# Will this change to a Trainium2 kernel pass its check?

The kernel runs 3 model parts in a row (falcon, hunyuan, whisper) on the 8 cores of one Trainium2 chip. It is written with Tile and Bass and kept as a source tree under src/, which a build step joins into one file. The check builds it, runs it in the instruction-level simulator with the race detector on, and compares the outputs with a reference. The source before the change passes.

## The change

~~~diff
--- a/src/common/ffn.py
+++ b/src/common/ffn.py
@@ -25,6 +25,7 @@
         for r in range(8):
             nc.tensor.matmul(ps[rows, 128 * j:128 * j + 128], recv[:, r, j, :], env.consts.ident[:],
                              start=False, stop=j == count - 1 and r == 7)
+        yield pe_us(8 * 128)
     return ps[rows, :]
 def total_few(env, recv, bias, n, span, banks):
     nc, count = env.nc, recv.shape[2]
@@ -93,8 +94,8 @@
         for j in range(0, count, 4):
             k = min(4, count - j)
             c = slice(128 * (m0 + j), 128 * (m0 + j + k))
-            close(total(env, recv[:, :, j:j + k, :], self.bias[:, c], rows, sum_banks[(j // 4) % len(sum_banks)]), c)
-            yield pe_us(8 * k * 128)
+            ps = yield from total(env, recv[:, :, j:j + k, :], self.bias[:, c], rows, sum_banks[(j // 4) % len(sum_banks)])
+            close(ps, c)
 def until_sent(gen):
     for us in gen:
         if us == SENT:
--- a/src/falcon/stages.py
+++ b/src/falcon/stages.py
@@ -146,7 +146,7 @@
         at = [self.slots.take(ffn.SLOT) for _ in range(ffn.SENDS + ffn.RECVS)]
         self.down = ffn.Down(env, self.b_down, self.x1, self.y, self.hid_x, self.hid_y, self.hid_b, at[:ffn.SENDS], at[ffn.SENDS:])
         first = self.down.first((0, 1, 2, 3), (4, 5))
-        self.later = self.down.later((6, 7), (6, 7))
+        self.later = self.down.later((6, 7), (7,))
         env.filler.add(self.later_products())
         run(first)
     def later_products(self):
--- a/src/hunyuan/self_attn.py
+++ b/src/hunyuan/self_attn.py
@@ -20,7 +20,7 @@
             for c in range(2):
                 nc.tensor.matmul(ps[:, c, 0:HALF], q[:, head, 128 * i:128 * i + 128], k[:, head, HALF * c:HALF * c + HALF], start=True, stop=True)
             nc.vector.reduce_max(low[:, i:i + 1], ps[:, :, 0:HALF], axis=AX.XY)
-            env.filler.warm(0.27)
+            env.fill(0.5)
             yield 0.4
         split_max(env, low[:], self.pad[head], M_ROW)
     def max_rows(self, head, turn_bank):
--- a/src/hunyuan/stages.py
+++ b/src/hunyuan/stages.py
@@ -75,7 +75,6 @@
         att.max_rows(1, 6)
         close(0)
         run(att.head(1, (0, 2), (4, 5)))
-        env.fill(0.5)
         close(1)
         env.filler.finish()
         flat, mix_t = mix[:].rearrange("p r h e -> p (r h e)"), env.tile("h_mixt", [128, KD, OWN], BF, self.map.exps[1].start)
~~~

## Review

The diff changes total and Sums.run in src/common/ffn.py, where the sum now yields after each column block, and in src/falcon/stages.py the banks passed to later, whose sums take bank 7 alone. This look opens src/common/ffn.py from its top. Which function takes the sum banks, and which matmuls, starts and stops share one bank?

~~~text
$ cat -n src/common/ffn.py | sed -n '1,80p'
1	from contextlib import nullcontext
2	from src.common.order import pe_us
3	from src.common.types import ACTF, BF, F32
4	from src.common.vectors import add_row
5	SENT = 0.0
6	PAUSE = 1e3
7	def up(env, weight, kd, h, cores, m, hid, bias, bank):
8	    nc, t = env.nc, h.shape[3]
9	    n = cores.stop - cores.start
10	    ps = env.bank("up_ps", [128, n, t], F32, bank)
11	    for k in range(kd):
12	        nc.tensor.matmul(ps[:], weight(k), h[:, cores, k, :], start=k == 0, stop=k == kd - 1)
13	    last = nc.scalar.activation(hid[:, m, :], ps[:].rearrange("p r t -> p (r t)"), ACTF.Gelu_apprx_tanh, bias=bias)
14	    return pe_us(kd * n * t), last
15	def down(env, weight, mh, hid, bank):
16	    ps = env.bank("dn_ps", [128, hid.shape[2]], F32, bank)
17	    for m in range(mh):
18	        env.nc.tensor.matmul(ps[:], weight(m), hid[:, m, :], start=m == 0, stop=m == mh - 1)
19	    return ps
20	def total(env, recv, bias, rows, bank):
21	    nc, count, n = env.nc, recv.shape[2], rows.stop - rows.start
22	    ps = env.bank("sum_ps", [128, 128 * count], F32, bank)
23	    add_row(env, ps[rows, :], bias, n)
24	    for j in range(count):
25	        for r in range(8):
26	            nc.tensor.matmul(ps[rows, 128 * j:128 * j + 128], recv[:, r, j, :], env.consts.ident[:],
27	                             start=False, stop=j == count - 1 and r == 7)
28	    return ps[rows, :]
29	def total_few(env, recv, bias, n, span, banks):
30	    nc, count = env.nc, recv.shape[2]
31	    ps = env.bank("few_ps", [128, count, n], F32, banks[0])
32	    for r in range(8):
33	        nc.tensor.matmul(ps[:], env.consts.ident[:], recv[:, r, :, :], start=r == 0, stop=r == 7)
34	    sums = env.tile("few_sums", [128, count, n], F32, span)
35	    nc.vector.tensor_copy(sums[:], ps[:])
36	    blocks = []
37	    for i, j0 in enumerate(range(0, count, 4)):
38	        k = min(4, count - j0)
39	        out = env.bank("few_out", [n, 128 * k], F32, banks[i])
40	        add_row(env, out[:], bias[:, 128 * j0:128 * (j0 + k)], n)
41	        for j in range(k):
42	            nc.tensor.matmul(out[:, 128 * j:128 * j + 128], sums[:, j0 + j, :], env.consts.ident32[:], start=False, stop=j == k - 1)
43	        blocks.append(out[:])
44	    return blocks
45	class Sums:
46	    def __init__(self, env, weight, mh, bias, send_at, recv_at):
47	        self.env, self.weight, self.mh, self.bias = env, weight, mh, bias
48	        self.send_at, self.recv_at, self.n = send_at, recv_at, 0
49	        self.few = None
50	        self.dense = ()
51	    def pipelined(self, pieces, m0, count, send, banks):
52	        env, groups = self.env, [(j, piece) for j in range(count) for piece in pieces]
53	        def steps(i):
54	            j, (hid, _, _) = groups[i]
55	            c = slice(128 * (m0 + j), 128 * (m0 + j) + 128)
56	            return [(self.weight(m, c), hid[:, m, :]) for m in range(self.mh)]
57	        def out(i, ps):
58	            return ps[:, 0:groups[i][1][0].shape[2]]
59	        def evacuate(i, ps):
60	            j, (_, place, view) = groups[i]
61	            return env.evac.copy(place(send, j), view(out(i, ps)), only=engine(i))
62	        def engine(i):
63	            return ("act", "dve")[(i // len(pieces) + i) % 2]
64	        wide = max(hid.shape[2] for hid, _, _ in pieces)
65	        env.pipeline.run("dn_ps", len(groups), [128, wide], banks, steps, evacuate, self.dense, [send], engine, out)
66	    def run(self, pieces, m0, count, rows, close, banks, sum_banks, stream=None, early=False):
67	        env, t, n = self.env, rows.stop - rows.start, 0
68	        send = env.tile("send", [128, 8, count, t], BF, self.send_at[self.n % len(self.send_at)])
69	        recv = env.tile("recv", [128, 8, count, t], BF, self.recv_at[self.n % len(self.recv_at)])
70	        flat = "p r j t -> p r (j t)"
71	        to = recv[:].rearrange(flat)
72	        self.n += 1
73	        with env.exchange.open(to, stream=stream) if early else nullcontext() as ex:
74	            if self.dense:
75	                self.pipelined(pieces, m0, count, send, banks)
76	            for j in range(0 if self.dense else count):
77	                c = slice(128 * (m0 + j), 128 * (m0 + j) + 128)
78	                for hid, place, view in pieces:
79	                    ps = down(env, lambda m: self.weight(m, c), self.mh, hid, banks[n % len(banks)])
80	                    n += 1
~~~

In src/common/ffn.py total opens sum_ps, adds the bias row and issues eight matmuls per column block, and total_few is separate; its callers were not shown beyond line 80. This look reads the rest of the file, where the second hunk lies. Who drives the generator that now yields inside total?

~~~text
$ cat -n src/common/ffn.py | sed -n '80,159p'
80	                    n += 1
81	                    env.evac.copy(place(send, j), view(ps[:]))
82	                    yield pe_us(self.mh * hid.shape[2])
83	            if early:
84	                ex.all_to_all(send[:].rearrange(flat))
85	        if not early:
86	            env.exchange.all_to_all(to, send[:].rearrange(flat), stream=stream)
87	        yield SENT
88	        if t < 32 and count > 8:
89	            for i, ps in enumerate(total_few(env, recv, self.bias, t, self.few, sum_banks)):
90	                close(ps, slice(128 * (m0 + 4 * i), 128 * (m0 + min(count, 4 * i + 4))))
91	            yield 3.0
92	            return
93	        for j in range(0, count, 4):
94	            k = min(4, count - j)
95	            c = slice(128 * (m0 + j), 128 * (m0 + j + k))
96	            close(total(env, recv[:, :, j:j + k, :], self.bias[:, c], rows, sum_banks[(j // 4) % len(sum_banks)]), c)
97	            yield pe_us(8 * k * 128)
98	def until_sent(gen):
99	    for us in gen:
100	        if us == SENT:
101	            return
102	        yield us
103	def lagged(gens, lag, before_last=None, done=lambda i: None, pause=False):
104	    waiting = []
105	    for i, gen in enumerate(gens):
106	        yield from until_sent(gen)
107	        waiting.append((i, gen))
108	        if len(waiting) > lag:
109	            first, gen = waiting.pop(0)
110	            yield from gen
111	            done(first)
112	    for i, gen in waiting:
113	        if before_last and i == len(gens) - 1:
114	            before_last()
115	        if pause and i == len(gens) - 1:
116	            yield PAUSE
117	        yield from gen
118	        done(i)
~~~

Lines 66-97 show Sums.run is a generator whose sums are taken after SENT, and lagged at lines 103-118 drives runs in turn; Down and its banks were not shown there. With the yield now inside total, close comes after the last yield. Which places call total, Sums, Down, later or lagged, and which pass sum banks?

~~~text
$ grep -rnE 'total\(|Sums|\.Down|def (first|later)|\.later|lagged|sum_banks|until_sent|PAUSE|SENT' src
src/hunyuan/close.py:2:from src.common.ffn import until_sent
src/hunyuan/close.py:46:        run(until_sent(down))
src/hunyuan/ffn.py:31:    def down(self, bias, chunks, recvs, span, banks, sum_banks, stream=None, early=False, done=lambda i: None):
src/hunyuan/ffn.py:36:        sums = ffn.Sums(env, lambda m, c: env.stream.take(f"h_wdn{m // 2 * 2}")[:, m % 2, c], MH, bias, send_at, recv_at)
src/hunyuan/ffn.py:43:        gens = [sums.run(self.pieces, m0, count, slice(0, n), close, banks, sum_banks, stream, early) for m0, count in chunks]
src/hunyuan/ffn.py:44:        return gens[0] if len(gens) == 1 else ffn.lagged(gens, len(recv_at) - 1, done=done, pause=True)
src/common/stream.py:52:    def first(self, tile, src):
src/common/ffn.py:5:SENT = 0.0
src/common/ffn.py:6:PAUSE = 1e3
src/common/ffn.py:20:def total(env, recv, bias, rows, bank):
src/common/ffn.py:45:class Sums:
src/common/ffn.py:66:    def run(self, pieces, m0, count, rows, close, banks, sum_banks, stream=None, early=False):
src/common/ffn.py:87:        yield SENT
src/common/ffn.py:89:            for i, ps in enumerate(total_few(env, recv, self.bias, t, self.few, sum_banks)):
src/common/ffn.py:96:            close(total(env, recv[:, :, j:j + k, :], self.bias[:, c], rows, sum_banks[(j // 4) % len(sum_banks)]), c)
src/common/ffn.py:98:def until_sent(gen):
src/common/ffn.py:100:        if us == SENT:
src/common/ffn.py:103:def lagged(gens, lag, before_last=None, done=lambda i: None, pause=False):
src/common/ffn.py:106:        yield from until_sent(gen)
src/common/ffn.py:116:            yield PAUSE
src/falcon/stages.py:147:        self.down = ffn.Down(env, self.b_down, self.x1, self.y, self.hid_x, self.hid_y, self.hid_b, at[:ffn.SENDS], at[ffn.SENDS:])
src/falcon/stages.py:149:        self.later = self.down.later((6, 7), (6, 7))
src/falcon/stages.py:150:        env.filler.add(self.later_products())
src/falcon/stages.py:152:    def later_products(self):
src/falcon/stages.py:153:        yield from self.later.products()
src/falcon/stages.py:156:        run(self.later.sums(slice(0, 2)))
src/falcon/stages.py:159:        yield from self.later.sums(slice(2, 4))
src/falcon/ffn.py:2:from src.common.ffn import lagged, until_sent
src/falcon/ffn.py:24:        self.sums = ffn.Sums(env, lambda m, c: env.stream.take(f"f_wdn{m // 2 * 2}")[:, m % 2, c], MH, b_down, send_at, recv_at)
src/falcon/ffn.py:31:    def first(self, *how):
src/falcon/ffn.py:37:        yield from lagged(gens, 2, before_last)
src/falcon/ffn.py:38:    def later(self, *how):
src/falcon/ffn.py:47:            yield from until_sent(gen)
~~~

The preceding reads left open who drives the run that holds a half-summed bank across a yield. The second file of the diff, src/falcon/stages.py, builds Down and changes the banks of its later part. Which steps run the later products?

~~~text
$ cat -n src/falcon/stages.py | sed -n '110,185p'
110	        env, plan = self.env, self.plan
111	        self.x1 = env.tile("f_x1", [128, D], F32, plan.att.end - D * 4)
112	        loads = plan_loads(env.ins)
113	        self.last_down = loads[-1]
114	        self.norm = Norm2(env, self.own, self.x1, self.gain, self.bias, plan.small, plan.rest.start + 4096)
115	        mix.project(env, self.all_mix, self.b_o, self.norm, (0, 1, 2, 3))
116	        env.stream.side(loads[KD // 4 - 1], plan.rest.start + 75008)
117	        self.norm.finish()
118	        env.fill(2.5)
119	    def send(self):
120	        env = self.env
121	        span = self.plan.rest.again()
122	        self.hid_x = env.tile("f_hidx", [128, MH, 512], BF, span)
123	        self.hid_y = env.tile("f_hidy", [128, MH, 256], BF, span)
124	        self.hid_b = env.tile("f_hidb", [128, MH, 256], BF, span)
125	        self.slots = span.again_from()
126	        self.alls = [env.tile("f_h2all", [128, 8, KD, PIECE], BF, span) for _ in range(4)]
127	        mine = Span(self.plan.rest.start + 70912, 4096)
128	        self.norm.send(0, self.alls[0], mine, 4)
129	        env.stream.hold(self.alls[0][:])
130	        env.stream.done(*[f"f_wo1{r}" for r in range(8)], last=f"f_wup{KD - 8}")
131	        for q in range(1, 4):
132	            self.norm.send(q, self.alls[q], mine, 4 + q % 2)
133	        env.stream.hold(self.alls[3][:])
134	        env.stream.side(self.last_down, self.plan.rest.start + 62464)
135	        env.stream.pump()
136	        env.fill(3.5)
137	    def up(self, between):
138	        env = self.env
139	        for q, (hid, first) in enumerate(((self.hid_x, 0), (self.hid_x, 256), (self.hid_y, 0), (self.hid_b, 0))):
140	            between.get(q, lambda: None)()
141	            ffn.up(env, (self.cols_tile, self.cols["b_up"]), self.alls[q], hid, first, (0, 1, 2, 3))
142	        env.stream.done(*[f"f_wup{k}" for k in range(0, KD - 4, 4)])
143	    def down_first(self, hand_over):
144	        env = self.env
145	        self.y = env.tile("f_y", [128, D], BF, hand_over)
146	        at = [self.slots.take(ffn.SLOT) for _ in range(ffn.SENDS + ffn.RECVS)]
147	        self.down = ffn.Down(env, self.b_down, self.x1, self.y, self.hid_x, self.hid_y, self.hid_b, at[:ffn.SENDS], at[ffn.SENDS:])
148	        first = self.down.first((0, 1, 2, 3), (4, 5))
149	        self.later = self.down.later((6, 7), (6, 7))
150	        env.filler.add(self.later_products())
151	        run(first)
152	    def later_products(self):
153	        yield from self.later.products()
154	        self.env.stream.done(*[f"f_wdn{m}" for m in range(0, MH - 2, 2)])
155	    def sum_columns(self):
156	        run(self.later.sums(slice(0, 2)))
157	    def close(self):
158	        env = self.env
159	        yield from self.later.sums(slice(2, 4))
160	        self.every = env.nc.dram_tensor("falcon_every", [8, 128, D], BF, addr_space="Shared")
161	        env.exchange.gather(self.every[:, :, :], self.y[:], "R p f -> S R p f", "late")
162	    def store(self):
163	        for block in BLOCKS:
164	            dst, src = rows_in_order(self.env.outs[0], self.every, *block, slice(0, D))
165	            self.env.nc.sync.dma_start(out=dst, in_=src)
~~~

Lines 148-159 show first uses product banks 0-3 with sums 4-5, later uses products 6-7 with sums 6-7 before the change, and close() yields from later.sums. The calls to Down point to src/falcon/ffn.py. How do products() and sums() there step the generators, and in what order do the runs finish?

~~~text
$ cat -n src/falcon/ffn.py | sed -n '1,60p'
1	from src.common import ffn
2	from src.common.ffn import lagged, until_sent
3	from src.common.owners import OWN2, REST
4	from src.common.types import ACTF, ALU
5	from src.falcon.config import KD, MH, NEXT_M, PIECE
6	FIRST = ((0, 3), (3, 3), (6, 3), (9, 2))
7	LATER = ((NEXT_M, 3), (NEXT_M + 3, 2))
8	SLOT, SENDS, RECVS = 3 * OWN2 * 8 * 2, 4, 4
9	def up(env, cols, h, hid_tile, first, banks):
10	    weights = [env.stream.take(f"f_wup{k}") for k in range(0, KD, 4)]
11	    tile, bias = cols
12	    hid = hid_tile[:, :, first:first + 8 * PIECE]
13	    def steps(m):
14	        return [(weights[k // 4][:, k % 4, 128 * m:128 * m + 128], h[:, :, k, :]) for k in range(KD)]
15	    def gelu(m, ps):
16	        return env.nc.scalar.activation(hid[:, m, :], ps[:].rearrange("p r t -> p (r t)"), ACTF.Gelu_apprx_tanh, bias=bias[:, m:m + 1])
17	    env.pipeline.run("f_up_ps", MH, [128, 8, PIECE], banks, steps, gelu, [h, *weights], [hid_tile, tile])
18	def piece(hid, at, q):
19	    return (hid, lambda send, j: send[:, :, j, at:at + PIECE * q].rearrange("p r (q t) -> p q r t", q=q),
20	            lambda ps: ps.rearrange("p (q r t) -> p q r t", q=q, t=PIECE))
21	class Down:
22	    def __init__(self, env, b_down, x1, y, hid_x, hid_y, hid_b, send_at, recv_at):
23	        self.env, self.x1, self.y = env, x1, y
24	        self.sums = ffn.Sums(env, lambda m, c: env.stream.take(f"f_wdn{m // 2 * 2}")[:, m % 2, c], MH, b_down, send_at, recv_at)
25	        self.reads = [hid_x, hid_y] + [env.stream.take(f"f_wdn{m}") for m in range(0, MH, 2)]
26	        self.next, self.rest = [piece(hid_x, 0, 2), piece(hid_y, 2 * PIECE, 1)], [piece(hid_b, 0, 1)]
27	    def run(self, pieces, m0, count, rows, *how, early=False):
28	        def close(ps, c):
29	            self.env.nc.vector.tensor_tensor(self.y[rows, c], ps, self.x1[rows, c], ALU.add)
30	        return self.sums.run(pieces, m0, count, rows, close, *how, early=early)
31	    def first(self, *how):
32	        self.sums.dense = self.reads
33	        gens = [self.run(self.next, m0, count, slice(0, OWN2), *how, early=True) for m0, count in FIRST]
34	        def before_last():
35	            self.sums.dense = ()
36	            self.env.fill(7.0)
37	        yield from lagged(gens, 2, before_last)
38	    def later(self, *how):
39	        gens = [self.run(self.next, m0, count, slice(0, OWN2), *how) for m0, count in LATER]
40	        gens += [self.run(self.rest, m0, 8, slice(OWN2, OWN2 + REST), *how) for m0 in (0, 8)]
41	        return Later(gens)
42	class Later:
43	    def __init__(self, gens):
44	        self.gens = gens
45	    def products(self):
46	        for gen in self.gens:
47	            yield from until_sent(gen)
48	    def sums(self, which):
49	        for gen in self.gens[which]:
50	            yield from gen
~~~

The stages file names close(), sum_columns() and down_first() but their callers were not shown, and the fourth and fifth hunks replace a filler.warm by env.fill and remove an env.fill(0.5). This look searches for these names across src/. Who steps the filler?

~~~text
$ grep -rnE 'sum_columns|\.close\(|down_first|filler|env\.fill\(|def (fill|warm|run|finish|bank)|def pe_us|spend|max_rows|def low' src
src/hunyuan/stages.py:51:                env.fill(3.0)
src/hunyuan/stages.py:55:                env.fill(2.0)
src/hunyuan/stages.py:57:        env.filler.finish()
src/hunyuan/stages.py:73:        att.max_rows(0, 6)
src/hunyuan/stages.py:75:        att.max_rows(1, 6)
src/hunyuan/stages.py:78:        env.fill(0.5)
src/hunyuan/stages.py:80:        env.filler.finish()
src/hunyuan/stages.py:83:        env.filler.warm(4.5)
src/hunyuan/stages.py:97:        env.filler.add(whisper.before((6, 7)))
src/hunyuan/stages.py:109:            env.filler.warm(1.0)
src/hunyuan/stages.py:116:        env.fill(2.0)
src/hunyuan/stages.py:121:            env.fill(1.5)
src/hunyuan/cross_kv.py:10:def run(env, mem, bias, gain, k_all, v_all, temp, banks):
src/hunyuan/cross_kv.py:30:    def finish():
src/hunyuan/close.py:23:        env.fill(5.0)
src/hunyuan/close.py:43:        env.fill(6.0)
src/hunyuan/close.py:47:        env.fill(4.5)
src/hunyuan/self_attn.py:1:from src.common.softmax import max_rows, split_max, weigh
src/hunyuan/self_attn.py:23:            env.filler.warm(0.27)
src/hunyuan/self_attn.py:26:    def max_rows(self, head, turn_bank):
src/hunyuan/self_attn.py:28:            max_rows(self.env, self.pad[head], slice(3 * c, 3 * c + 3), M_ROW, self.q[M_ROW:M_ROW + 2, head, HALF * c:HALF * c + HALF], turn_bank)
src/whisper/stages.py:42:    def run(self, x, y_at, more, quiet, close):
src/whisper/stages.py:53:        env.filler.finish()
src/whisper/stages.py:55:        env.filler.add(more)
src/whisper/stages.py:63:        env.fill(0.5)
src/whisper/stages.py:67:        env.fill(7.0)
src/whisper/stages.py:75:        env.fill(1.0)
src/whisper/stages.py:77:        env.fill(1.0)
src/whisper/stages.py:82:        env.fill(12.0)
src/whisper/cross_kv.py:16:def run(env, mems, b_cv, b_ck, k_t, v, mem_at, mem_t_at, banks):
src/whisper/cross.py:18:            env.fill(1.0)
src/whisper/cross.py:26:    env.fill(1.0)
src/whisper/ffn.py:5:def run(env, h, b_up, b_down, x, y, span, banks, between):
src/whisper/ffn.py:19:    env.fill(1.0)
src/schedule.py:19:def run(tc, ins, outs):
src/schedule.py:24:        env.exchange, env.evac, env.filler = Exchange(env), Evac(env), Fill(env)
src/schedule.py:34:    env.filler.add(hunyuan.before(sbuf_map.hall.again(), (6, 7)))
src/schedule.py:38:        env.filler.finish()
src/schedule.py:42:    falcon.down_first(sbuf_map.hand.again())
src/schedule.py:45:    env.fill(11.0)
(69 lines in all)
~~~

Later.products drives each generator to SENT and Later.sums resumes two runs each; src/schedule.py calls falcon.down_first at line 42 and fills at 45. This look reads src/schedule.py. Between which stages are sum_columns and close stepped?

~~~text
$ cat -n src/schedule.py | sed -n '17,64p'
17	from src.whisper.config import D as WD, T as WT
18	from src.whisper.stages import Whisper
19	def run(tc, ins, outs):
20	    pools = tc.sbuf_pool(name="sbuf", bufs=1), tc.psum_pool(name="psum", bufs=1)
21	    with pools[0] as sbuf, pools[1] as psum, tc.manual_schedule(engines={ENG.SP, ENG.PE, ENG.Pool}):
22	        env, sbuf_map = Env(tc, ins, outs, Arena(sbuf, psum)), SbufMap()
23	        env.consts = Consts(env, sbuf_map.const)
24	        env.exchange, env.evac, env.filler = Exchange(env), Evac(env), Fill(env)
25	        env.stream, env.pipeline = Stream(env, sbuf_map.ring), Pipeline(env)
26	        ffn = falcon_plan.ffn_loads(ins)
27	        env.stream.plan(falcon_plan.qkv_loads(ins) + falcon_plan.out_loads(ins) + ffn[:3] + ffn[4:-1])
28	        env.stream.plan(hunyuan_plan.loads(ins) + whisper_plan.loads(ins))
29	        layers(env, sbuf_map)
30	def layers(env, sbuf_map):
31	    falcon, hunyuan, whisper = Falcon(env, sbuf_map), Hunyuan(env, sbuf_map), Whisper(env, sbuf_map)
32	    falcon.projections()
33	    falcon.attention(hunyuan.fetch)
34	    env.filler.add(hunyuan.before(sbuf_map.hall.again(), (6, 7)))
35	    falcon.output()
36	    falcon.send()
37	    def send_before():
38	        env.filler.finish()
39	        hunyuan.send_before()
40	    falcon.up({1: send_before, 3: lambda: hunyuan.modulation(6)})
41	    hunyuan.make_room()
42	    falcon.down_first(sbuf_map.hand.again())
43	    whisper.fetch_vectors()
44	    hunyuan.attention_input(falcon.y[0:OWN, 0:D])
45	    env.fill(11.0)
46	    hunyuan.projections(falcon.sum_columns)
47	    env.filler.add(falcon.close())
48	    hunyuan.attention(whisper)
49	    hunyuan.cross_attention()
50	    whisper.fetch_rows()
51	    hunyuan.norm3()
52	    x_at = sbuf_map.hand.start + D * 2
53	    x = env.tile("w_x", [WT, WD], BF, x_at)
54	    more = hunyuan.feed_next(x[:])
55	    def close():
56	        env.filler.finish()
57	        hunyuan.store()
58	    whisper.run(x, x_at, more, falcon.store, close)
~~~

The fifth hunk removes env.fill(0.5) between att.head(1) and close(1), and the grep showed filler.finish() at line 80 of src/hunyuan/stages.py. This look reads that stage. Which banks, among them 6 and 7, do max_rows and head use while the filler still holds a generator?

~~~text
$ cat -n src/hunyuan/stages.py | sed -n '28,100p'
28	                yield lambda: ex.gather(mine[:], "R p k t -> S p k R t")
29	        norm_turn(env, mine, x, EPS, self.mod[1], self.mod[0], temp, "h_n1", (0, 1), 6.0, opened)
30	        env.stream.hold(self.h[:])
31	    def make_room(self):
32	        env, span = self.env, self.map.qkv.again()
33	        self.q, self.k = (env.tile(n, [128, MINE, T], BF, span) for n in ("h_q", "h_k"))
34	        self.v = env.tile("h_v", [128, TILES, MINE, V_W], BF, span)
35	        self.mix_at = span
36	        fill(env.nc.gpsimd, self.q[64:128, :, :], 0)
37	        fill(env.nc.gpsimd, self.k[64:128, :, :], 0)
38	        fill(env.nc.gpsimd, self.k[M_ROW:M_ROW + 2, :, :], 1)
39	        env.nc.gpsimd.memset(self.v[:, :, :, E:V_W], 1.0)
40	    def projections(self, between):
41	        env, q, k, v = self.env, self.q, self.k, self.v
42	        self.mix = env.tile("h_mix", [OWN, 8, MINE, E], BF, self.mix_at)
43	        project = qkv.Project(env, self.h, self.rows[0], (self.gain["qn"], self.gain["kn"]), q, k, v, self.map.exps)
44	        ps = project.multiply(0, (0, 1, 2, 3), 4)
45	        for pair in range(qkv.PAIRS):
46	            n = project.norm(pair, ps)
47	            if pair + 1 < qkv.PAIRS:
48	                ps = project.multiply(pair + 1, (0, 1, 2, 3), 4)
49	            else:
50	                env.stream.done("h_wqkv")
51	                env.fill(3.0)
52	            if pair == 0:
53	                between()
54	            else:
55	                env.fill(2.0)
56	            project.turn(pair, n, (5, 6))
57	        env.filler.finish()
58	        self.att = SelfAttention(env, q, k, v, self.map.pads.again(), self.map.exps)
59	    def attention(self, whisper):
60	        env, nc, att, mix, span = self.env, self.env.nc, self.att, self.mix, self.map.late_x.again()
61	        self.x1, self.xb_at = env.tile("h_x1", [OWN, D], F32, span), span.take(D * 2)
62	        self.xb = env.tile("h_xb", [OWN, D], BF, self.xb_at)
63	        b_cq, b_co = (row(env, f"h_b{n}", env.ins[f"hunyuan_b_{n}"], span) for n in ("cq", "co"))
64	        self.late_rows = b_cq, b_co, row(env, "h_bdown", env.ins["hunyuan_b_down"], self.map.b_down.again())
65	        def close(head):
66	            with env.exchange.open(mix[:, :, head, :]) as ex:
67	                run(att.pending)
68	                ex.all_to_all(att.rows[:, :, head, :])
69	        run(att.row_max(0, (0, 2)))
70	        second = att.row_max(1, (0,))
71	        for _ in range(3):
72	            next(second)
73	        att.max_rows(0, 6)
74	        merge(att.head(0, (2,), (4, 5)), second)
75	        att.max_rows(1, 6)
76	        close(0)
77	        run(att.head(1, (0, 2), (4, 5)))
78	        env.fill(0.5)
79	        close(1)
80	        env.filler.finish()
81	        flat, mix_t = mix[:].rearrange("p r h e -> p (r h e)"), env.tile("h_mixt", [128, KD, OWN], BF, self.map.exps[1].start)
82	        temp = env.tile("h_gated", [OWN, D], F32, self.map.exps[0].start)
83	        env.filler.warm(4.5)
84	        for i, (k0, count) in enumerate(((0, 4), (4, 4), (8, 3))):
85	            turn_all(env, mix_t[:, k0:k0 + count, :], flat[:, 128 * k0:], OWN, 128, count, (4 + i % 2,))
86	        def take(n, ps):
87	            at, width = BLOCKS3[n]
88	            c = slice(at, at + width)
89	            nc.vector.tensor_tensor(temp[:, c], ps, self.gates[0][:, c], ALU.mult)
90	            nc.vector.tensor_tensor(self.xb[:, c], temp[:, c], self.x[:, c], ALU.add)
91	            nc.gpsimd.tensor_tensor(self.x1[:, c], temp[:, c], self.x[:, c], ALU.add)
92	        names = [f"h_wo{k}" for k in range(KD)]
93	        cross.output(env, mix_t, lambda k: env.stream.take(names[k])[:, 0, :], self.rows[1], names, take, (0, 1, 2), f"h_wcq{KD - 1}")
94	        whisper.make_room()
95	        whisper.fetch()
96	        env.stream.pump()
97	        env.filler.add(whisper.before((6, 7)))
98	    def cross_attention(self):
99	        env, nc = self.env, self.env.nc
100	        span = self.map.cross.again()
~~~

The two bodies of the filler and of bank were not shown by the earlier list, which was cut at 40 lines. This look searches for their definitions. Where are class Fill, bank, pe_us and run defined?

~~~text
$ grep -rnE 'class Fill|def (fill|warm|add|finish|bank|pe_us|max_rows|split_max|add_row|run)\b' src/common
src/common/arena.py:31:    def bank(self, name, shape, dtype, bank):
src/common/order.py:5:def run(gen):
src/common/order.py:17:class Fill:
src/common/order.py:20:    def add(self, gen):
src/common/order.py:22:    def fill(self, us):
src/common/order.py:30:    def warm(self, us):
src/common/order.py:36:    def finish(self, count=None):
src/common/order.py:41:def pe_us(columns):
src/common/consts.py:4:def fill(engine, tile, value):
src/common/vectors.py:44:def add_row(env, ps, bias, rows, start=True, stop=False):
src/common/env.py:6:    def fill(self, us):
src/common/ffn.py:66:    def run(self, pieces, m0, count, rows, close, banks, sum_banks, stream=None, early=False):
src/common/exchange.py:25:    def run(self, moves, stream=None):
src/common/softmax.py:2:def split_max(env, low, pad, at):
src/common/softmax.py:6:def max_rows(env, pad, tiles, at, dst, bank):
src/common/pipeline.py:8:    def run(self, name, count, shape, banks, steps, evacuate, reads, writes, engine=lambda i: "act", out=lambda i, ps: ps[:]):
~~~

The definitions lie in src/common/order.py (run, Fill, pe_us) and arena.py line 31. Lines 47-80 of the schedule and stage put falcon.close in the filler during attention; max_rows takes bank 6 and falcon's later sums now bank 7. Hazards: a half-summed bank reused at a yield, and the gather issued inside an open exchange. How do fill, warm, merge and finish step the generator?

~~~text
$ cat -n src/common/order.py | sed -n '1,60p'
1	from collections import deque
2	from concourse import mybir
3	from src.common.types import F32
4	WARM_US, WARM_BANK = 0.133, 7
5	def run(gen):
6	    for _ in gen:
7	        pass
8	def merge(main, other, ahead=0):
9	    gens = [other] * ahead + [main]
10	    for g in gens:
11	        next(g, None)
12	    live = [main, other]
13	    while live:
14	        for g in list(live):
15	            if next(g, live) is live:
16	                live.remove(g)
17	class Fill:
18	    def __init__(self, env):
19	        self.env, self.queue = env, deque()
20	    def add(self, gen):
21	        self.queue.append(gen)
22	    def fill(self, us):
23	        while self.queue and us > 0:
24	            took = next(self.queue[0], None)
25	            if took is None:
26	                self.queue.popleft()
27	            else:
28	                us -= took
29	        self.warm(us)
30	    def warm(self, us):
31	        n = int(us / WARM_US)
32	        if n > 0:
33	            ps, zeros = self.env.bank("warm_ps", [128, 256], F32, WARM_BANK), self.env.consts.idle
34	            for _ in range(n):
35	                self.env.nc.tensor.matmul(ps[:], zeros[:, 0:128], zeros, start=True, stop=True)
36	    def finish(self, count=None):
37	        for _ in range(len(self.queue) if count is None else count):
38	            run(self.queue.popleft())
39	def behind(env, inst, other):
40	    env.tc.add_manual_dep(getattr(inst, "ins", inst), other.ins.name, mybir.DependencyInfo(mybir.DependencyClass.Sync, mybir.DependencyReason.DATA), reason="order")
41	def pe_us(columns):
42	    return columns / 1950.0
~~~

Under Fill.fill, warm issues matmuls only with time left after the queue; its bank is 7 (src/common/order.py line 4), the bank of the now split sum. A direct warm issued while that sum is open would open a tile on the same bank. Which places call warm directly, which banks does hunyuan pass to its down sums, and which lines name bank 6 or 7?

~~~text
$ grep -rnE '\.warm\(|WARM|[(, ][67],?\)|\.down\(|filler\.(add|finish|queue)|pending|def feed_next|yield from self\.ffn|async def|def (open|gather|all_to_all)\b|merge\(' src
src/hunyuan/stages.py:56:            project.turn(pair, n, (5, 6))
src/hunyuan/stages.py:57:        env.filler.finish()
src/hunyuan/stages.py:67:                run(att.pending)
src/hunyuan/stages.py:73:        att.max_rows(0, 6)
src/hunyuan/stages.py:74:        merge(att.head(0, (2,), (4, 5)), second)
src/hunyuan/stages.py:75:        att.max_rows(1, 6)
src/hunyuan/stages.py:80:        env.filler.finish()
src/hunyuan/stages.py:83:        env.filler.warm(4.5)
src/hunyuan/stages.py:97:        env.filler.add(whisper.before((6, 7)))
src/hunyuan/stages.py:109:            env.filler.warm(1.0)
src/hunyuan/close.py:17:        self.x_more = env.tile("h_x_more", [MORE, D], F32, self.map.late_x.start + D * 6)
src/hunyuan/close.py:37:    def feed_next(self, x):
src/hunyuan/close.py:45:        down = part.down(self.late_rows[2], ALL_CHUNKS, (span.sub(MH * 4 * NEXT * 8),), span, (0, 1, 2), (3, 4, 5), early=True)
src/hunyuan/close.py:62:        yield from self.more.up(self.b_up, 2, span, (6, 7), last=True)
src/hunyuan/close.py:63:        yield from self.more.down(self.late_rows[2], CHUNKS, (self.map.next.again(), self.map.w_up0.again()), span, (6, 7), (6, 7), "late", done=collect)
src/hunyuan/modulate.py:56:    return [cols[:, KD * j:KD * j + KD] for j in range(6)]
src/hunyuan/self_attn.py:23:            env.filler.warm(0.27)
src/hunyuan/self_attn.py:43:        self.pending = sums()
src/whisper/stages.py:53:        env.filler.finish()
src/whisper/stages.py:55:        env.filler.add(more)
src/whisper/ffn.py:36:        nc.tensor.matmul(ps[:], env.consts.ident[0:T, 0:T], recv[:, r, :], start=False, stop=r == 7)
src/schedule.py:34:    env.filler.add(hunyuan.before(sbuf_map.hall.again(), (6, 7)))
src/schedule.py:38:        env.filler.finish()
src/schedule.py:40:    falcon.up({1: send_before, 3: lambda: hunyuan.modulation(6)})
src/schedule.py:47:    env.filler.add(falcon.close())
src/schedule.py:56:        env.filler.finish()
src/common/order.py:4:WARM_US, WARM_BANK = 0.133, 7
src/common/order.py:8:def merge(main, other, ahead=0):
src/common/order.py:29:        self.warm(us)
src/common/order.py:31:        n = int(us / WARM_US)
src/common/order.py:33:            ps, zeros = self.env.bank("warm_ps", [128, 256], F32, WARM_BANK), self.env.consts.idle
src/common/ffn.py:27:                             start=False, stop=j == count - 1 and r == 7)
src/common/ffn.py:33:        nc.tensor.matmul(ps[:], env.consts.ident[:], recv[:, r, :, :], start=r == 0, stop=r == 7)
src/common/exchange.py:14:    def gather(self, in_, pattern="R p f -> S p R f"):
src/common/exchange.py:16:    def all_to_all(self, in_, pattern="R p S f -> S p R f"):
src/common/exchange.py:22:    def open(self, *outs, stream=None):
src/common/exchange.py:28:    def gather(self, out, in_, pattern="R p f -> S p R f", stream=None):
src/common/exchange.py:30:    def all_to_all(self, out, in_, pattern="R p S f -> S p R f", stream=None):
src/falcon/stages.py:60:            fold.query_key(0, parts[0], 7)
src/falcon/stages.py:61:            fold.query_key(1, parts[1], 7)
(50 lines in all)
~~~

The list, cut at 40 of 50 lines, shows direct warm calls at src/hunyuan/stages.py:83 and 109 and src/hunyuan/self_attn.py:23, the last replaced by fill; close.py:63 sums in banks 6 and 7 in the filler. Hunk four lies in self_attn.py. How often does row_max fill, and which banks do head and pending take?

~~~text
$ cat -n src/hunyuan/self_attn.py | sed -n '1,65p'
1	from src.common.softmax import max_rows, split_max, weigh
2	from src.common.types import ACTF, AX, BF, F32
3	from src.hunyuan.config import E, M_ROW, MINE, OWN, T, TILES
4	HALF = T // 2
5	class SelfAttention:
6	    def __init__(self, env, q, k, v, span, exps):
7	        self.env, self.q, self.k, self.v = env, q, k, v
8	        self.low = [env.tile("h_low", [128, TILES], F32, span) for _ in range(MINE)]
9	        self.inv = [env.tile("h_inv", [OWN, 8], F32, span) for _ in range(MINE)]
10	        self.pad = [env.tile("h_pad", [128, TILES, M_ROW + 2], BF, span) for _ in range(MINE)]
11	        self.rows = env.tile("h_rows", [OWN, 8, MINE, E], BF, span)
12	        self.p_at = [span.start for span in exps]
13	        for t in self.pad:
14	            env.nc.gpsimd.memset(t[:], 0.0)
15	    def row_max(self, head, bank_pairs):
16	        env, nc, q, k = self.env, self.env.nc, self.q, self.k
17	        low = self.low[head]
18	        for i in range(TILES):
19	            ps = env.bank("h_s_ps", [128, 2, 512], F32, bank_pairs[i % len(bank_pairs)])
20	            for c in range(2):
21	                nc.tensor.matmul(ps[:, c, 0:HALF], q[:, head, 128 * i:128 * i + 128], k[:, head, HALF * c:HALF * c + HALF], start=True, stop=True)
22	            nc.vector.reduce_max(low[:, i:i + 1], ps[:, :, 0:HALF], axis=AX.XY)
23	            env.filler.warm(0.27)
24	            yield 0.4
25	        split_max(env, low[:], self.pad[head], M_ROW)
26	    def max_rows(self, head, turn_bank):
27	        for c in range(2):
28	            max_rows(self.env, self.pad[head], slice(3 * c, 3 * c + 3), M_ROW, self.q[M_ROW:M_ROW + 2, head, HALF * c:HALF * c + HALF], turn_bank)
29	    def head(self, head, bank_pairs, out_banks):
30	        env, nc, q, k, v = self.env, self.env.nc, self.q, self.k, self.v
31	        p = env.tile("h_p", [128, TILES, T], BF, self.p_at[head % 2])
32	        for j in range(TILES):
33	            ps = env.bank("h_st_ps", [128, 2, 512], F32, bank_pairs[j % len(bank_pairs)])
34	            for c in range(2):
35	                nc.tensor.matmul(ps[:, c, 0:HALF], k[:, head, 128 * j:128 * j + 128], q[:, head, HALF * c:HALF * c + HALF], start=True, stop=True)
36	            nc.scalar.activation(p[:, j, :].rearrange("p (c t) -> p c t", c=2), ps[:, :, 0:HALF], ACTF.Exp)
37	            yield 0.4
38	        def sums():
39	            for c in range(2):
40	                owners = slice(4 * c, 4 * c + 4)
41	                yield from weigh(env, lambda r: [(j, p[:, j, OWN * r:OWN * r + OWN]) for j in range(TILES)],
42	                                 lambda j: v[:, j, head, 0:E + 1], owners, E, self.rows[:, owners, head, :], self.inv[head][:, owners], out_banks[c])
43	        self.pending = sums()
~~~

row_max, at src/hunyuan/self_attn.py:18-24, fills once per tile after its matmuls and reduction; head takes banks 2-3 or 0-3 and no fill, pending takes 4-5 through weigh, whose body was not read. Bank 7 is left to the falcon sums. Open: the Tile release rule, the exchange code, src/hunyuan/ffn.py beyond the grep, and the whisper banks. Does the check pass with the sum held open in bank 7?

## Verdict

1. total now yields after each column block, so sum_ps stays open across other work; close follows the last yield. Falcon's later sums use bank 7 alone, not 6 and 7. row_max calls fill instead of warm, and one fill(0.5) is gone.
2. Main risk: warm writes bank 7 (order.py:4, 33). A direct warm issued while a sum is open would open a tile on that bank; the warm in self_attn.py:23 is now a fill, which steps the queue. fill reaches warm with time left only when its queue is empty (order.py:23-29), hence after the sum closed. The warm at hunyuan/stages.py:83 follows finish at line 80.
3. Bank 6: max_rows takes it at stages.py:73 and 75 while a sum may be open. The change to (7,) keeps the sum out of it. row_max and head use pairs from 0 and 2, pending 4 and 5.
4. sum_columns is driven by run without interleaving (falcon/stages.py:156), so the turn in banks 5 and 6 comes after it.
5. falcon.first sums in 4 and 5; run(first) puts nothing between yields, and before_last fills only between generators.
6. The products of later reach SENT before attention: finish at stages.py:57 precedes the add of falcon.close, so the sums wait for exchanges already issued.
7. Open, weighed as likely harmless: weigh, the exchange streams if the gather comes earlier, and hunyuan's down sums in 6 and 7 beside whisper.

Forecast: passes.

## The check

~~~text
tile_stack_falcon_hunyuan_whisper.py: 49 modules, 2124 lines
Relative error of output 0 in the simulator: 4.584e-03
Relative error of output 1 in the simulator: 4.956e-03
Relative error of output 2 in the simulator: 6.627e-03
1 passed
~~~

## What the pass rests on

The check passed with the sum open in bank 7. max_rows takes bank 6 at src/hunyuan/stages.py:73 and 75, which points to the bank choice as the thing that matters. The form of a failure likely depends on bank() in src/common/arena.py. Does bank() guard an older bank tile when a new one is opened?

~~~text
$ cat -n src/common/arena.py | sed -n '1,55p'
1	from math import prod
2	from src.common.types import size_of
3	ALIGN = 32
4	BANK = 2048
5	def bytes_of(shape, dtype):
6	    return prod(shape[1:]) * size_of(dtype)
7	class Span:
8	    def __init__(self, start, size, name="span"):
9	        self.start, self.end, self.at, self.name = start, start + size, start, name
10	    def take(self, size):
11	        at = self.at
12	        self.at += -(-size // ALIGN) * ALIGN
13	        assert self.at <= self.end, f"{self.name}: {self.at - self.end} bytes too many"
14	        return at
15	    def sub(self, size, name=None):
16	        return Span(self.take(size), size, name or self.name)
17	    def again(self):
18	        return Span(self.start, self.end - self.start, self.name)
19	    def again_from(self):
20	        return Span(self.at, self.end - self.at, self.name)
21	    @property
22	    def left(self):
23	        return self.end - self.at
24	class Arena:
25	    def __init__(self, sbuf, psum):
26	        self.sbuf, self.psum = sbuf, psum
27	    def tile(self, name, shape, dtype, at):
28	        if isinstance(at, Span):
29	            at = at.take(bytes_of(shape, dtype))
30	        return self.sbuf.tile(list(shape), dtype, name=name, offset=at)
31	    def bank(self, name, shape, dtype, bank):
32	        return self.psum.tile(list(shape), dtype, name=name, offset=bank * BANK)
~~~

The count of fills before max_rows is still unknown, as row_max fills once per tile. Which values do TILES, T, REST and OWN2 have, so that the open sum at src/hunyuan/stages.py:73 can be located?

~~~text
$ grep -rnE '\bTILES\b.*=|^T\b|\bT,.*=|REST\b.*=|OWN2\b.*=|M_ROW.*=' src
src/hunyuan/config.py:2:T, D, HID = 768, 1408, 6144
src/hunyuan/config.py:3:OWN, TILES = OWN2, 6
src/hunyuan/config.py:15:M_ROW = 96
src/whisper/cross.py:24:        nc.tensor.matmul(ps[0:M_ROW + 2, i, :], pad[:, i, :], c.ident[0:T, 0:T], start=True, stop=True)
src/whisper/config.py:1:T, D, HID = 96, 1280, 5120
src/whisper/config.py:12:M_ROW = E
src/whisper/self_attn.py:26:        nc.tensor.matmul(ps[:, i, :], c.ident[0:T, 0:T], c.upper[0:T, 0:T], start=False, stop=True)
src/whisper/ffn.py:36:        nc.tensor.matmul(ps[:], env.consts.ident[0:T, 0:T], recv[:, r, :], start=False, stop=r == 7)
src/common/owners.py:1:NEXT, MORE, REST = 12, 84, 32
src/common/owners.py:2:OWN2 = NEXT + MORE
src/falcon/config.py:1:T, D, HID = 1024, 2048, 8192
src/falcon/config.py:4:TILES = T // 128
src/falcon/ffn.py:33:        gens = [self.run(self.next, m0, count, slice(0, OWN2), *how, early=True) for m0, count in FIRST]
~~~

src/common/arena.py:31-32 places each bank tile at bank times 2048 with no guard of its own, and src/hunyuan/config.py:3 gives TILES = 6. Fills before src/hunyuan/stages.py:73: 6 of head 0 plus 3 of head 1, 9 in all; a sum run over 8 column blocks yields 8 times. Does the ninth step leave a sum open in bank 6 if the old pair (6, 7) returns?

The change gives falcon's later sums bank 7 alone, so that no half-summed tile lies in bank 6 when max_rows takes it at src/hunyuan/stages.py:73. With (6, 7) the ninth yield comes after the first column block of the second run's first group, whose bank is 6. max_rows then opens a tile on the bank while 3 of the 4 column blocks and the close are still to be issued. The new tile should wait for the release of the sum, whose last uses stand behind it in program order.

~~~diff
--- a/src/falcon/stages.py
+++ b/src/falcon/stages.py
@@ -146,7 +146,7 @@
         at = [self.slots.take(ffn.SLOT) for _ in range(ffn.SENDS + ffn.RECVS)]
         self.down = ffn.Down(env, self.b_down, self.x1, self.y, self.hid_x, self.hid_y, self.hid_b, at[:ffn.SENDS], at[ffn.SENDS:])
         first = self.down.first((0, 1, 2, 3), (4, 5))
-        self.later = self.down.later((6, 7), (7,))
+        self.later = self.down.later((6, 7), (6, 7))
         env.filler.add(self.later_products())
         run(first)
     def later_products(self):
~~~

Deadlock at the build: Tile's scheduler should report a wait for a tile slot or release between the open sum_ps tile in bank 6 and the tile that max_rows opens there.

~~~text
tile_stack_falcon_hunyuan_whisper.py: 49 modules, 2124 lines
E   concourse.bass_interp.DeadlockException: Deadlock detected!
E   Tile h_wcq8_4690 (needed by I-7783, InstRemoteWaitInc from src/common/stream.py:45) is waiting for a slot of tag 'offset=38400 bytes=2816 bufs=1 align_bytes=32' of pool 'sbuf' (bufs=1); live tiles on the bytes of that tag's free slots: h_wo0_3041.
E   Tile max_ps_4363 (needed by I-4364, InstMatmult from src/common/softmax.py:11) is waiting for a slot of tag 'offset=12288 bytes=2048 bufs=1 align_bytes=32' of pool 'psum' (bufs=1); all of that tag's slots are held by sum_ps_4353.
E   If the tiles on a line above must be live at the same time, raise bufs= for their tag or give some of them another tag.
E   If tiles on the same bytes must be live at the same time, give one of them other bytes, for example with offset= or a larger ring window.
Core 0 deadlocked waiting for tile slot h_wcq8_4690 (space=SB, bytes=360448, tag=Some("offset=38400 bytes=2816 bufs=1 align_bytes=32_sbuf_95")) in I-7783
Core 0 deadlocked waiting for tile slot max_ps_4363 (space=PSUM, bytes=262144, tag=Some("offset=12288 bytes=2048 bufs=1 align_bytes=32_psum_98")) in I-4364
(cores stuck: [0]; every core's waits and its program are in check.log)
1 failed
~~~

## Why

In the changed src/common/ffn.py, total yields while sum_ps is open, and row_max in src/hunyuan/self_attn.py steps falcon.close through env.fill. Nine fills precede max_rows at src/hunyuan/stages.py:73, so a sum is then half issued. With falcon's later sums in bank 7 alone the kernel passed. With only the pair (6, 7) put back, Tile's scheduler refused the build: max_ps waited for offset 12288, bank 6, held by sum_ps, whose remaining matmuls and close were written behind it. No run isolates the exchange of warm for fill or the removed env.fill(0.5). In these versions, sharing bank 6 between max_rows and the later sums held while each sum was issued and closed without a yield; with the yield inside, it failed, and sums in bank 7 held.

Read before the verdict: src/common/ffn.py:1-80, src/common/ffn.py:80-159, src/falcon/stages.py:110-185, src/falcon/ffn.py:1-60, src/schedule.py:17-64, src/hunyuan/stages.py:28-100, src/common/order.py:1-60, src/hunyuan/self_attn.py:1-65.
